# Will this change to a Trainium2 kernel pass its check?

The kernel runs 3 model parts in a row (falcon3, mt5d, qwen306) on the 8 cores of one Trainium2 chip. It is written with Tile and Bass and kept as a source tree under src/, which a build step joins into one file. The check builds it, runs it in the instruction-level simulator with the race detector on, and compares the outputs with a reference. The source before the change passes.

## The change

~~~diff
--- a/src/mt5d/attention.py
+++ b/src/mt5d/attention.py
@@ -57,12 +57,10 @@
         pt = env.ps.tile([128, n, 128], BF16, banks[slot % 2], "pt")
         for k in range(n):
             transpose(env, pt[:, k, 0 : b.width], p[:, slot, k * 128 : (k + 1) * 128], rows=b.width)
-        at, cut = slot * n, (n + 1) // 2
-        nc.vector.tensor_copy(ptb[:, at : at + cut, :], pt[:, 0:cut, 0 : b.width])
-        if cut < n:
-            nc.scalar.copy(ptb[:, at + cut : at + n, :], pt[:, cut:n, 0 : b.width])
+        copy = nc.scalar.copy if slot % 2 else nc.vector.tensor_copy
+        copy(ptb[:, slot * n : slot * n + n, :], pt[:, :, 0 : b.width])
         yield 0.05 + 0.06 * n, 0
-    yield 0, 0.3 + 0.07 * n
+    yield 0, 0.2 + 0.08 * n
     mix = env.ps.tile([128, 3, 128], F32, banks[2], "mix")
     for h, (tile, _) in enumerate(c.HEADS):
         if b.slots == 1 and h == 1:
@@ -75,7 +73,7 @@
     out = sb[f"m_mix{i}_{b.name}"]
     second = mix[64:128, 0, 64 : 64 + b.w] if b.slots == 1 else mix[64:128, 1, 0 : b.w]
     nc.vector.tensor_copy(out[0:64, 0, :], mix[0:64, 0, 0 : b.w])
-    nc.scalar.copy(out[64:128, 0, :], second)
+    nc.vector.tensor_copy(out[64:128, 0, :], second)
     nc.vector.tensor_copy(out[64:128, 1, :], mix[64:128, 2, 0 : b.w])
     exchange.gather(env, f"m{i}_{b.name}", out[:].rearrange("p m t -> p (m t)"))
     env.weaver.signal(f"m{i}_{b.name}", 6.0 if b.split else 4.0)
--- a/src/qwen306/attention.py
+++ b/src/qwen306/attention.py
@@ -35,10 +35,10 @@
     q = turned[:, 0:32].rearrange("p (g c b) -> p c b g", g=2, c=4)
     for b in range(4):
         nc.vector.tensor_scalar(blocks[:, :, b, 2 * b : 2 * b + 2], q[:, :, b, :], c.SCALE, None, ALU.mult)
-    nc.scalar.copy(sb["q_kx"][:], turned[:, 32:48])
+    nc.vector.tensor_copy(sb["q_kx"][:], turned[:, 32:48])
     full = sb["q_qf"][:, :, 0:8].rearrange("p c (b g) -> p c b g", g=2)
-    nc.scalar.activation(full, q, ACT.Copy, scale=c.SCALE)
-    yield 0.2, 1.2
+    nc.vector.tensor_scalar(full, q, c.SCALE, None, ALU.mult)
+    yield 0.2, 0.9
 def attend(env, bank):
     nc, sb = env.nc, env.sb
     s = env.ps.tile([128, 1024], F32, bank, "s")
@@ -55,8 +55,7 @@
     for k in range(5):
         n = 128 if k < 4 else c.B
         transpose(env, pt[0:n, k, :], sb["q_p"][:, k * 128 : k * 128 + n])
-    nc.vector.tensor_copy(sb["q_pt"][:, 0:2, :], pt[:, 0:2, :])
-    nc.scalar.copy(sb["q_pt"][:, 2:4, :], pt[:, 2:4, :])
+    nc.vector.tensor_copy(sb["q_pt"][:, 0:4, :], pt[:, 0:4, :])
     nc.vector.tensor_copy(sb["q_pt"][0 : c.B, 4, :], pt[0 : c.B, 4, :])
     yield 0.5, 0.5
     mix = env.ps.tile([128, 4, 16, 2], F32, bank + 1, "mix")
--- a/src/qwen306/cache.py
+++ b/src/qwen306/cache.py
@@ -30,8 +30,8 @@
         for i in range(2):
             for s in range(c.ST):
                 transpose(env, ps[:, i, s, :], sb[f"q_kn{b // 4}"][:, b % 4 + i, s, :])
-        for i, copy in enumerate((nc.vector.tensor_copy, nc.scalar.copy)):
-            copy(sb[f"q_kT{b // 8}"][:, b % 8 + i, :], ps[:, i].rearrange("p s e -> p (s e)"))
+        copy = nc.scalar.copy if b % 4 else nc.vector.tensor_copy
+        copy(sb[f"q_kT{b // 8}"][:, b % 8 : b % 8 + 2, :], ps[:].rearrange("p b s e -> p b (s e)"))
         yield 8 * 0.07, 2.4
     env.weaver.signal("keys")
 
~~~

## Review

The change moves PSUM evacuation copies between the scalar and vector engines in mt5d/attention.py, qwen306/attention.py and qwen306/cache.py, and alters yield costs. This listing asks which files make up src, so that PSUM placement and tile allocation can be located.

~~~text
$ wc -l src/*
    1 src/NAME
  206 src/build.py
   54 src/common/arena.py
   27 src/common/consts.py
   41 src/common/env.py
   35 src/common/exchange.py
   30 src/common/gains.py
   27 src/common/gate.py
   29 src/common/norm.py
   13 src/common/pe.py
   39 src/common/rehearsal.py
   30 src/common/shards.py
   24 src/common/softmax.py
   34 src/common/stream.py
   60 src/common/weave.py
   27 src/falcon3/attention.py
   14 src/falcon3/config.py
   65 src/falcon3/ffn.py
   25 src/falcon3/oproj.py
   38 src/falcon3/output.py
   95 src/falcon3/plan.py
   55 src/falcon3/prep.py
   36 src/falcon3/qkv.py
   68 src/falcon3/tasks.py
    6 src/main.py
  136 src/mt5d/attention.py
   24 src/mt5d/config.py
   57 src/mt5d/ffn.py
   30 src/mt5d/memory.py
   75 src/mt5d/plan.py
   16 src/mt5d/prepare.py
   75 src/mt5d/tasks.py
   70 src/qwen306/attention.py
   44 src/qwen306/blocks.py
   36 src/qwen306/cache.py
    8 src/qwen306/config.py
   63 src/qwen306/plan.py
   30 src/qwen306/tasks.py
   71 src/schedule.py
 1814 total
~~~

The listing showed 39 files, with src/common/arena.py and src/schedule.py among the shared machinery. This read asks how src/mt5d/attention.py writes and reads pt, ptb, mix and the m_mix tile whose copies the change moves.

~~~text
$ cat -n src/mt5d/attention.py | sed -n '1,80p'
1	from concourse import mybir
2	from src.common import exchange, gains
3	from src.common.arena import BF16, F32
4	from src.common.norm import begin_norm, norm
5	from src.common.pe import cost, mm_group, transpose
6	from src.common.softmax import masked_softmax, softmax
7	from src.mt5d import config as c
8	ALU = mybir.AluOpType
9	def begin_normed(env, b, x, gain, lo, hi):
10	    tmp = {name: env.sb[f"m_{name}_{b.name}"][:, lo:hi, :] for name in ("sq", "xg")}
11	    begin_norm(env, x[:, lo:hi, :], gains.of(env, gain)[:, lo:hi], hi - lo, b.n, tmp)
12	def normed(env, b, bank):
13	    tmp = {name: env.sb[f"m_{name}_{b.name}"][:] for name in ("sq", "xg", "r")}
14	    yield from norm(env, env.sb[f"m_h_{b.name}"][:], c.K, b.n, c.D, tmp, bank)
15	def query_groups(env, b, w, out):
16	    own = env.ds(env.half_pe * b.w, b.w) if b.split else slice(0, b.n)
17	    for m, at in enumerate(c.TILES):
18	        mm_group(env.nc, out[:, m, :], [(env.sb[w][:, k, at : at + 128], env.sb[f"m_h_{b.name}"][:, k, own]) for k in range(c.K)])
19	def take_queries(env, b, ps):
20	    env.nc.vector.tensor_scalar(env.sb[f"m_q_{b.name}"][:, :, 0 : b.w], ps, c.SCALE, None, ALU.mult)
21	def project_self(env, b, banks):
22	    nc, sb = env.nc, env.sb
23	    h = sb[f"m_h_{b.name}"]
24	    q = env.ps.tile([128, 2, b.w], F32, banks[0], "q")
25	    query_groups(env, b, "m_wq", q)
26	    k = env.ps.tile([128, 2, b.n], F32, banks[1], "k")
27	    for m, at in enumerate(c.TILES):
28	        mm_group(nc, k[:, m, :], [(sb["m_wk"][:, j, at : at + 128], h[:, j, :]) for j in range(c.K)])
29	    take_queries(env, b, q[:])
30	    nc.scalar.copy(sb[f"m_k_{b.name}"][:], k[:])
31	    pv = env.ps.tile([128, 2, c.HW], F32, banks[2], "v")
32	    for i, (t, n) in enumerate(b.tiles):
33	        mm_group(nc, pv[0:n, i, :], [(h[:, j, t : t + n], sb["m_wv"][:, j, :]) for j in range(c.K)])
34	        nc.vector.tensor_copy(sb[f"m_v_{b.name}"][0:n, i, :], pv[0:n, i, :])
35	    return cost(12, b.w) + cost(12, b.n) + cost(6 * len(b.tiles), c.HW)
36	def scores(env, b, keys, n, banks):
37	    views = {}
38	    if b.slots == 1:
39	        tile = env.ps.tile([128, n], F32, banks[0], "s")
40	        views[0], starts, of = tile, (0, 0, 0), (0, 0, 0)
41	    else:
42	        views[0] = env.ps.tile([b.w, n], F32, banks[0], "s")
43	        views[1] = env.ps.tile([b.w, 2 * n], F32, banks[1], "s")
44	        starts, of = (0, 0, n), (0, 1, 1)
45	    for h, (tile, at) in enumerate(c.HEADS):
46	        _, row, rows = b.rows[h]
47	        q, lo, hi = env.sb[f"m_q_{b.name}"][at : at + 64, tile, 0:rows], starts[h], starts[h] + n
48	        cuts = [lo] + [x for x in (512, 1024) if lo < x < hi] + [hi]
49	        for x, y in zip(cuts, cuts[1:]):
50	            out = views[of[h]][row : row + rows, x:y]
51	            env.nc.tensor.matmul(out, lhsT=q, rhs=keys[at : at + 64, tile, x - lo : y - lo], start=True, stop=True)
52	    return [views[of[s]][:, starts[s] : starts[s] + n] for s in range(b.slots)]
53	def mixed(env, b, i, p, v, banks):
54	    nc, sb = env.nc, env.sb
55	    n, ptb = len(v), sb[f"m_pt_{b.name}"]
56	    for slot in range(b.slots):
57	        pt = env.ps.tile([128, n, 128], BF16, banks[slot % 2], "pt")
58	        for k in range(n):
59	            transpose(env, pt[:, k, 0 : b.width], p[:, slot, k * 128 : (k + 1) * 128], rows=b.width)
60	        at, cut = slot * n, (n + 1) // 2
61	        nc.vector.tensor_copy(ptb[:, at : at + cut, :], pt[:, 0:cut, 0 : b.width])
62	        if cut < n:
63	            nc.scalar.copy(ptb[:, at + cut : at + n, :], pt[:, cut:n, 0 : b.width])
64	        yield 0.05 + 0.06 * n, 0
65	    yield 0, 0.3 + 0.07 * n
66	    mix = env.ps.tile([128, 3, 128], F32, banks[2], "mix")
67	    for h, (tile, _) in enumerate(c.HEADS):
68	        if b.slots == 1 and h == 1:
69	            continue
70	        slot, row, rows = b.rows[h]
71	        cols = slice(0, 128) if b.slots == 1 and h == 0 else slice(row, row + rows)
72	        at = c.TILES[tile]
73	        pairs = [(v[k][:, at : at + 128], ptb[:, slot * n + k, cols]) for k in range(n)]
74	        mm_group(nc, mix[:, h, 0 : cols.stop - cols.start], pairs)
75	    out = sb[f"m_mix{i}_{b.name}"]
76	    second = mix[64:128, 0, 64 : 64 + b.w] if b.slots == 1 else mix[64:128, 1, 0 : b.w]
77	    nc.vector.tensor_copy(out[0:64, 0, :], mix[0:64, 0, 0 : b.w])
78	    nc.scalar.copy(out[64:128, 0, :], second)
79	    nc.vector.tensor_copy(out[64:128, 1, :], mix[64:128, 2, 0 : b.w])
80	    exchange.gather(env, f"m{i}_{b.name}", out[:].rearrange("p m t -> p (m t)"))
~~~

The listing named src/qwen306/attention.py with 70 lines. This read asks which tiles the moved copies of q_kx, q_qf and q_pt read and write, and in which PSUM banks turned, s, pt and mix lie.

~~~text
$ cat -n src/qwen306/attention.py | sed -n '1,70p'
1	from concourse import mybir
2	from src.common import gains
3	from src.common.arena import BF16, F32
4	from src.common.norm import begin_norm, inv_rms, norm
5	from src.common.pe import cost, mm_group, transpose
6	from src.common.softmax import softmax
7	from src.qwen306 import config as c
8	ALU = mybir.AluOpType
9	ACT = mybir.ActivationFunctionType
10	def normed(env, x, gain, bank):
11	    tmp = {name: env.sb["q_" + name][:] for name in ("sq", "xg", "r")}
12	    begin_norm(env, x, gains.of(env, gain), c.K, c.B, tmp)
13	    yield 0, 0.4
14	    yield from norm(env, env.sb["q_h"][:], c.K, c.B, c.D, tmp, bank)
15	def project(env, bank):
16	    nc, sb = env.nc, env.sb
17	    yield "loaded:q_wv"
18	    ps = env.ps.tile([128, 512], F32, bank, "qkv")
19	    for i, (w, at) in enumerate((("q_wq", 0), ("q_wq", 128), ("q_wk", 0))):
20	        mm_group(nc, ps[:, i * 16 : i * 16 + 16], [(sb[w][:, k, at : at + 128], sb["q_h"][:, k, :]) for k in range(c.K)])
21	    mm_group(nc, ps[0:16, 128:256], [(sb["q_h"][:, k, :], sb["q_wv"][:, k, :]) for k in range(c.K)])
22	    nc.scalar.activation(sb["q_sq3"][:], ps[:, 0:48], ACT.Square)
23	    nc.vector.tensor_copy(sb["q_vn"][:], ps[0:16, 128:256])
24	    yield cost(24, 16) + cost(8, 128), 0.4
25	    sums = env.ps.tile([128, 48], F32, bank + 1, "sums")
26	    nc.tensor.matmul(sums[:], lhsT=sb["ones32"][:], rhs=sb["q_sq3"][:], start=True, stop=True)
27	    r = sb["q_r3"]
28	    inv_rms(env, r[:], sums[:], c.HEAD)
29	    for name, cols in (("qwen306_g_qn", slice(0, 32)), ("qwen306_g_kn", slice(32, 48))):
30	        nc.vector.scalar_tensor_tensor(sb["q_qk"][:, cols], ps[:, cols], gains.of(env, name), r[:, cols], ALU.mult, ALU.mult)
31	    yield 0.3, 1.2
32	    turned = env.ps.tile([128, 48], F32, bank, "turned")
33	    nc.tensor.matmul(turned[:], lhsT=sb["q_rope"][:], rhs=sb["q_qk"][:], start=True, stop=True)
34	    blocks = sb["q_qb"][:].rearrange("p (c b) n -> p c b n", b=4)
35	    q = turned[:, 0:32].rearrange("p (g c b) -> p c b g", g=2, c=4)
36	    for b in range(4):
37	        nc.vector.tensor_scalar(blocks[:, :, b, 2 * b : 2 * b + 2], q[:, :, b, :], c.SCALE, None, ALU.mult)
38	    nc.scalar.copy(sb["q_kx"][:], turned[:, 32:48])
39	    full = sb["q_qf"][:, :, 0:8].rearrange("p c (b g) -> p c b g", g=2)
40	    nc.scalar.activation(full, q, ACT.Copy, scale=c.SCALE)
41	    yield 0.2, 1.2
42	def attend(env, bank):
43	    nc, sb = env.nc, env.sb
44	    s = env.ps.tile([128, 1024], F32, bank, "s")
45	    for b in range(c.B):
46	        rows = slice(b // 4 * 32, b // 4 * 32 + 32)
47	        nc.tensor.matmul(s[rows, 0 : c.PAST], lhsT=sb["q_qb"][:, b, :], rhs=sb[f"q_kT{b // 8}"][:, b % 8, :], start=b % 4 == 0, stop=b % 4 == 3)
48	    new = s[:, c.PAST : c.COLS]
49	    nc.tensor.matmul(new, lhsT=sb["q_qf"][:].rearrange("p c n -> p (c n)"), rhs=sb["q_kx"][:], start=True, stop=False)
50	    nc.tensor.matmul(new, lhsT=sb["q_maskT"][:], rhs=sb["ident"][0 : c.B, 0 : c.B], start=False, stop=True)
51	    yield 2.4, 0.2
52	    yield from softmax(env, [(sb["q_p"][:], s[:, 0 : c.COLS], sb["q_stat"][:])], c.COLS)
53	    yield "loaded:q_v3"
54	    pt = env.ps.tile([128, 5, 128], BF16, bank, "pt")
55	    for k in range(5):
56	        n = 128 if k < 4 else c.B
57	        transpose(env, pt[0:n, k, :], sb["q_p"][:, k * 128 : k * 128 + n])
58	    nc.vector.tensor_copy(sb["q_pt"][:, 0:2, :], pt[:, 0:2, :])
59	    nc.scalar.copy(sb["q_pt"][:, 2:4, :], pt[:, 2:4, :])
60	    nc.vector.tensor_copy(sb["q_pt"][0 : c.B, 4, :], pt[0 : c.B, 4, :])
61	    yield 0.5, 0.5
62	    mix = env.ps.tile([128, 4, 16, 2], F32, bank + 1, "mix")
63	    nc.tensor.matmul(mix[:].rearrange("p c b g -> p (c b g)"), lhsT=sb["q_vn"][:], rhs=sb["q_pt"][0 : c.B, 4, :], start=True, stop=False)
64	    for b in range(c.B):
65	        at = b // 4 * 32 + b % 4 * 2
66	        for k in range(c.ST):
67	            last = b == c.B - 1 and k == c.ST - 1
68	            nc.tensor.matmul(mix[:, b // 4, b % 4, :], lhsT=sb[f"q_v{b // 4}"][:, b % 4, k, :], rhs=sb["q_pt"][:, k, at : at + 2], start=False, stop=last)
69	    nc.vector.tensor_copy(sb["q_mix"][:].rearrange("p g (c b) -> p c b g", c=4), mix[:, :, 0:4, :])
70	    yield 2.0, 0.3
~~~

The listing named src/qwen306/cache.py with 36 lines. This read asks what shape and bank ps has, how b runs in the loop, and whether the slice b % 8 to b % 8 + 2 stays inside the q_kT tile.

~~~text
$ cat -n src/qwen306/cache.py | sed -n '1,36p'
1	from concourse import mybir
2	from src.common import consts, gains
3	from src.common.arena import BF16
4	from src.common.pe import transpose
5	from src.qwen306 import config as c
6	ALU = mybir.AluOpType
7	def prepare(env):
8	    nc, sb = env.nc, env.sb
9	    rot = sb["q_rot"][:]
10	    consts.diagonal(nc, rot, 128, -1.0, ahead=-64)
11	    nc.gpsimd.affine_select(out=rot, in_=rot, pattern=[[-1, 128]], compare_op=ALU.not_equal, fill=1.0, base=64, channel_multiplier=1)
12	    nc.gpsimd.memset(sb["q_maskT"][:], 0.0)
13	    nc.gpsimd.affine_select(
14	        out=sb["q_maskT"][:], in_=sb["q_maskT"][:], pattern=[[-4, 4], [-1, 16], [0, 2]],
15	        compare_op=ALU.is_equal, fill=consts.OFF, base=0, channel_multiplier=1,
16	    )
17	    nc.gpsimd.memset(sb["q_qb"][:], 0.0)
18	    nc.gpsimd.memset(sb["q_qf"][:], 0.0)
19	def rope_matrix(env):
20	    nc, sb = env.nc, env.sb
21	    cos, sin = gains.of(env, "qwen306_cos"), gains.of(env, "qwen306_sin")
22	    nc.vector.tensor_scalar(sb["q_rot"][:], sb["q_rot"][:], sin, None, ALU.mult)
23	    nc.vector.scalar_tensor_tensor(sb["q_rope"][:], sb["ident32"][:], cos, sb["q_rot"][:], ALU.mult, ALU.add)
24	def keys(env, bank):
25	    nc, sb = env.nc, env.sb
26	    for b in range(0, c.B, 2):
27	        yield f"loaded:q_kn{b // 4}"
28	        yield f"bank:{bank}"
29	        ps = env.ps.tile([128, 2, c.ST, 128], BF16, bank, "kT")
30	        for i in range(2):
31	            for s in range(c.ST):
32	                transpose(env, ps[:, i, s, :], sb[f"q_kn{b // 4}"][:, b % 4 + i, s, :])
33	        for i, copy in enumerate((nc.vector.tensor_copy, nc.scalar.copy)):
34	            copy(sb[f"q_kT{b // 8}"][:, b % 8 + i, :], ps[:, i].rearrange("p s e -> p (s e)"))
35	        yield 8 * 0.07, 2.4
36	    env.weaver.signal("keys")
~~~

The three reads showed copies covering the same elements as before. Hazards to settle: PSUM bank reuse, SBUF arena reuse, and order across engines. How does src/common/env.py allocate env.ps tiles?

~~~text
$ cat -n src/common/env.py | sed -n '1,41p'
1	from concourse import bass
2	from src.common.arena import Arena, Banks, place
3	from src.common.exchange import GROUPS, Exchanges
4	from src.common.rehearsal import Blank, Recorder
5	from src.common.stream import Stream
6	from src.common.weave import Weaver
7	class Env:
8	    def __init__(self, tc, ins, outs, sb, ps, sizes):
9	        self.tc, self.nc, self.ins, self.outs, self.sb, self.ps, self.sizes = tc, tc.nc, ins, outs, sb, ps, sizes
10	        self.weaver = Weaver(self)
11	        self.stream = Stream(self)
12	    def begin(self, step):
13	        self.sb.step = step
14	    def lend(self, src):
15	        if isinstance(src, Blank):
16	            self.sb.lent.add(src.buffer)
17	    def ds(self, start, n):
18	        return start if isinstance(start, Blank) else bass.ds(start, n)
19	    def ranks(self):
20	        self.pid_dve = self.nc.vector.partition_id()
21	        self.half_dve = self.pid_dve % 2
22	        self.pid_pool = self.nc.gpsimd.partition_id()
23	    def rank_pe(self):
24	        self.half_pe = self.nc.tensor.partition_id() % 2
25	    def play(self, cc, declared, play):
26	        self.exchanges = Exchanges(self, cc, declared)
27	        play(self)
28	        return self.weaver.log, self.exchanges.taken
29	def perform(tc, ins, outs, bufs, declared, play):
30	    recorder = Recorder(bufs)
31	    env = Env(Blank(), Blank(), Blank(), recorder, Blank(), recorder.sizes)
32	    for name in declared:
33	        recorder[name]
34	    log, sems = env.play(Blank(), declared, play)
35	    clock = [0.0] + [at for at, _, _ in log]
36	    plan = place(bufs, recorder.spans, clock, recorder.lent, env.stream.loaded)
37	    with tc.tile_pool(name="arena", bufs=1) as sbuf, tc.psum_pool(name="banks", bufs=1) as psum:
38	        env = Env(tc, ins, outs, Arena(sbuf, plan), Banks(psum), {name: b.bytes for name, b in plan.items()})
39	        free = [env.sb[name][:] for name in declared]
40	        with tc.collective(replica_groups=GROUPS, shared_outs=free, sems=sems) as cc:
41	            assert env.play(cc, declared, play) == (log, sems), "the schedule differs from its rehearsal"
~~~

The three reads named sb tiles such as q_kT, q_kn, q_qf and m_mix without showing where they lie. This read asks how src/common/arena.py places SBUF and PSUM tiles and what decides when the bytes of one pass to another.

~~~text
$ cat -n src/common/arena.py | sed -n '1,54p'
1	from concourse import mybir
2	SBUF_BYTES = 207 * 1024
3	BANK = 2048
4	F32, BF16 = mybir.dt.float32, mybir.dt.bfloat16
5	WIDTH = {F32: 4, BF16: 2}
6	class Buf:
7	    def __init__(self, name, shape, dtype):
8	        self.name, self.shape, self.dtype = name, list(shape), dtype
9	        size = WIDTH[dtype]
10	        for n in shape[1:]:
11	            size *= n
12	        self.bytes = -(-size // 32) * 32
13	        self.offset = self.first = self.last = self.since = self.until = self.margin = None
14	def solve(bufs, slack=0.0):
15	    placed = []
16	    def apart(a, b):
17	        first, then = (a, b) if a.last < b.first else (b, a)
18	        margin = first.margin if first.margin > 5 else first.margin * slack
19	        return first.last < then.first and first.until + margin <= then.since
20	    for b in sorted(bufs, key=lambda b: (-b.bytes, b.first)):
21	        at = 0
22	        for o in sorted((o for o in placed if not apart(o, b)), key=lambda o: o.offset):
23	            if at + b.bytes <= o.offset:
24	                break
25	            at = max(at, o.offset + o.bytes)
26	        b.offset = at
27	        placed.append(b)
28	    return max(b.offset + b.bytes for b in placed)
29	def place(bufs, spans, clock, lent, loaded):
30	    used = [b for b in bufs if b.name in spans]
31	    for b in used:
32	        b.first, b.last = spans[b.name]
33	        b.since, b.until = clock[b.first], clock[b.last]
34	        b.margin = 12.0 if b.name in lent else 3.0
35	        if b.name in loaded:
36	            b.margin = 0.0
37	    for slack in (1.5, 1.0, 0.6, 0.3, 0.0):
38	        if solve(used, slack) <= SBUF_BYTES:
39	            return {b.name: b for b in used}
40	    raise AssertionError(f"SBUF plan needs {solve(used)} of {SBUF_BYTES} bytes")
41	class Arena:
42	    def __init__(self, pool, plan):
43	        self.pool, self.plan, self.tiles = pool, plan, {}
44	    def __getitem__(self, name):
45	        if name not in self.tiles:
46	            b = self.plan[name]
47	            self.tiles[name] = self.pool.tile(b.shape, b.dtype, name=name, offset=b.offset)
48	        return self.tiles[name]
49	class Banks:
50	    def __init__(self, pool):
51	        self.pool, self.count = pool, 0
52	    def tile(self, shape, dtype, bank, name="ps"):
53	        self.count += 1
54	        return self.pool.tile(list(shape), dtype, name=f"{name}_{self.count}", offset=bank * BANK)
~~~

The mt5d read showed mixed and scores taking a banks list. This read asks which tasks src/schedule.py lists and which banks it hands them.

~~~text
$ cat -n src/schedule.py | sed -n '1,71p'
1	from src.common import consts, env as environment, exchange, gains
2	from src.falcon3 import config as f
3	from src.falcon3 import ffn, output
4	from src.falcon3 import plan as f_plan
5	from src.falcon3 import tasks as f_tasks
6	from src.mt5d import config as m
7	from src.mt5d import memory, prepare
8	from src.mt5d import plan as m_plan
9	from src.mt5d import tasks as m_tasks
10	from src.qwen306 import cache
11	from src.qwen306 import plan as q_plan
12	from src.qwen306 import tasks as q_tasks
13	URGENT = ("front", "project0", "hidden_a", "short", "whole", "qwen306")
14	DECLARED = ("f_mixall0", "f_mixall1", "f_xall0", "f_xall1")
15	def all_bufs():
16	    return consts.bufs() + gains.bufs() + f_plan.bufs() + m_plan.bufs() + q_plan.bufs()
17	def early(env):
18	    for b in m.BLOCKS.values():
19	        prepare.mask(env, b)
20	    cache.prepare(env)
21	def first_block(env):
22	    yield "hidden_a"
23	    exchange.open(env, "first", "m_firstall")
24	    open_part(env, 0)
25	    def send(env):
26	        m_tasks.send_first(env)
27	        m_tasks.send_part(env, 0)
28	    yield from ffn.down_part(env, f.BLOCKS[0], send)
29	def second_block(env):
30	    yield "hidden_a"
31	    open_part(env, 1)
32	    yield from ffn.down_part(env, f.BLOCKS[1], lambda env: m_tasks.send_part(env, 1))
33	def open_part(env, i):
34	    name, _ = m.PARTS[i]
35	    exchange.open(env, name, f"m_{name}all")
36	    exchange.open(env, f"got:{name}", f"m_{name}got")
37	def keys(env):
38	    yield "sent:m0_s"
39	    yield "loaded:q_kn0"
40	    cache.rope_matrix(env)
41	    yield from cache.keys(env, 2)
42	def play(env):
43	    m_plan.window_loads(env)
44	    f_plan.loads(env)
45	    m_plan.loads(env)
46	    q_plan.loads(env)
47	    a, b = f.BLOCKS
48	    env.weaver.run([
49	        ("front", f_tasks.front(env, early)),
50	        ("project0", f_tasks.project(env, 0)),
51	        ("hidden_a", ffn.hidden_part(env, a)),
52	        ("project1", f_tasks.project(env, 1)),
53	        ("hidden_b", ffn.hidden_part(env, b, grain=8)),
54	        ("down_a", first_block(env)),
55	        ("whole", m_tasks.block(env, m.BLOCKS["w"], (0, 3, 1))),
56	        ("short", m_tasks.short(env, (6, 7, 6))),
57	        ("residual", m_tasks.residual(env)),
58	        ("most", m_tasks.add_part(env, 0, 5)),
59	        ("down_b", second_block(env)),
60	        ("rest", m_tasks.add_part(env, 1, 5)),
61	        ("reduce_a", output.reduce(env, a, "sent:m0_s")),
62	        ("qwen306", q_tasks.chain(env, 6)),
63	        ("memory", memory.task(env, 2)),
64	        ("keys", keys(env)),
65	        ("reduce_b", output.reduce(env, b, "sent:m0_w")),
66	        ("store_a", output.store(env, a)),
67	        ("store_b", output.store(env, b)),
68	    ], URGENT, (18.0, 46.0))
69	def run(tc, ins, outs):
70	    with tc.manual_schedule():
71	        environment.perform(tc, ins, outs, all_bufs(), DECLARED, play)
~~~

The change touches an m_mix tile that is handed to exchange.gather at line 80 of src/mt5d/attention.py. This read asks how src/common/exchange.py orders its send after the writers of m_mix, and which semaphores it increments or waits on.

~~~text
$ cat -n src/common/exchange.py | sed -n '1,35p'
1	from src.common.arena import F32
2	GROUPS = [list(range(8))]
3	class Exchanges:
4	    def __init__(self, env, cc, declared):
5	        self.env, self.cc, self.declared, self.taken, self.live = env, cc, declared, 0, {}
6	    def sem(self):
7	        self.taken += 1
8	        return self.cc.sems[self.taken - 1]
9	    def open(self, name, dst):
10	        out, word = self.env.sb[dst][:], None
11	        if dst not in self.declared:
12	            word = self.sem()
13	            self.cc.shared_outs = (*self.cc.shared_outs, out)
14	            signal = self.cc.remote_sem_update_broadcast(word, release=[out])
15	            self.cc.last_word = signal.ins.remote_sem_inc()
16	        self.live[name] = (dst, word, self.sem())
17	    def send(self, name, src, how, pattern):
18	        dst, word, data = self.live.pop(name)
19	        self.env.lend(src)
20	        cc, out = self.cc, self.env.sb[dst][:]
21	        if word is not None:
22	            cc.wait_inc(word, cc.last_word, block_collective=True)
23	        inc = cc.remote_dma_broadcast_einops(out, src, remote_sem=data, **{how: pattern})
24	        cc.wait_inc(data, inc, acquire=[out])
25	def open(env, name, dst):
26	    env.exchanges.open(name, dst)
27	def gather(env, name, src):
28	    env.exchanges.send(name, src, "repeat", "R p f -> S p R f")
29	def spread(env, name, src):
30	    env.exchanges.send(name, src, "rearrange", "R p (S f) -> S p R f")
31	def sum8(env, recv, rows, cols, bank, name="sum"):
32	    ps = env.ps.tile([rows, cols], F32, bank, name)
33	    for r in range(8):
34	        env.nc.tensor.matmul(ps[:], lhsT=env.sb["ident"][0:rows, 0:rows], rhs=recv[:, r, :], start=r == 0, stop=r == 7)
35	    return ps
~~~

The qwen reads named the tiles q_kn, q_kT, q_kx, q_qf and q_pt. This read asks in src/qwen306/plan.py for their shapes.

~~~text
$ cat -n src/qwen306/plan.py | sed -n '1,63p'
1	from src.common.arena import BF16, F32, Buf
2	from src.qwen306 import config as c
3	def bufs():
4	    w = [
5	        Buf("q_kT0", [128, 8, c.PAST], BF16),
6	        Buf("q_kT1", [128, 8, c.PAST], BF16),
7	        Buf("q_wq", [128, c.K, 256], BF16),
8	        Buf("q_wk", [128, c.K, 128], BF16),
9	        Buf("q_wv", [128, c.K, 128], BF16),
10	        Buf("q_wo", [128, c.G, c.D], BF16),
11	    ]
12	    for i in range(4):
13	        w += [Buf(f"q_kn{i}", [128, 4, c.ST, 128], BF16), Buf(f"q_v{i}", [128, 4, c.ST, 128], BF16)]
14	    for i in range(2):
15	        w += [Buf(f"q_wg{i}", [128, 4, c.OWN_FFN], BF16), Buf(f"q_wu{i}", [128, 4, c.OWN_FFN], BF16)]
16	        w.append(Buf(f"q_wd{i}", [128, c.KH, c.D // 2], BF16))
17	    a = [
18	        Buf("q_rot", [128, 128], F32),
19	        Buf("q_rope", [128, 128], BF16),
20	        Buf("q_maskT", [c.B, 128], BF16),
21	        Buf("q_x", [128, c.K, c.B], BF16),
22	        Buf("q_h", [128, c.K, c.B], BF16),
23	        Buf("q_sq", [128, c.K, c.B], BF16),
24	        Buf("q_xg", [128, c.K, c.B], F32),
25	        Buf("q_r", [128, c.B], F32),
26	        Buf("q_r3", [128, 48], F32),
27	        Buf("q_sq3", [128, 48], F32),
28	        Buf("q_qk", [128, 48], BF16),
29	        Buf("q_vn", [c.B, 128], BF16),
30	        Buf("q_kx", [128, c.B], BF16),
31	        Buf("q_qb", [128, c.B, 32], BF16),
32	        Buf("q_qf", [128, 4, 32], BF16),
33	        Buf("q_stat", [128, 3], F32),
34	        Buf("q_p", [128, c.COLS], BF16),
35	        Buf("q_pt", [128, 5, 128], BF16),
36	        Buf("q_mix", [128, c.G, c.B], BF16),
37	        Buf("q_x1", [128, c.K, c.B], F32),
38	        Buf("q_th", [128, c.KH, c.B], F32),
39	        Buf("q_hid", [128, c.KH, c.B], BF16),
40	        Buf("q_y2", [128, c.K, c.B], BF16),
41	        Buf("q_out", [c.B, c.D], BF16),
42	    ]
43	    for i in range(2):
44	        a += [Buf(f"q_send{i}", [128, c.K, c.B], BF16), Buf(f"q_recv{i}", [128, 8, c.K * c.B], BF16)]
45	    return w + a
46	def loads(env):
47	    add, ins = env.stream.add, env.ins
48	    for i in range(4):
49	        add(f"q_kn{i}", cache(ins["qwen306_k_past"])[:, i * 4 : i * 4 + 4], "burst0")
50	    for buf, name in (("q_wq", "w_q"), ("q_wk", "w_k"), ("q_wv", "w_v")):
51	        add(buf, tiles(ins, name), "burst1")
52	    for i in range(4):
53	        add(f"q_v{i}", cache(ins["qwen306_v_past"])[:, i * 4 : i * 4 + 4], f"burst{1 + i // 2}")
54	    add("q_wo", tiles(ins, "w_o"), "burst2")
55	    for i in range(2):
56	        add(f"q_wg{i}", tiles(ins, "w_gate")[:, i * 4 : i * 4 + 4, :], "burst3")
57	        add(f"q_wu{i}", tiles(ins, "w_up")[:, i * 4 : i * 4 + 4, :], "burst3")
58	    for i in range(2):
59	        add(f"q_wd{i}", tiles(ins, "w_down")[:, :, i * 512 : i * 512 + 512], "burst3")
60	def tiles(ins, name):
61	    return ins["qwen306_" + name].rearrange("(k p) n -> p k n", p=128)
62	def cache(past):
63	    return past.rearrange("b o (p s) e -> p (b o) s e", s=c.ST)
~~~

PSUM banks are fixed and tiles may outlive a yield. The question of memory reuse may be answered in prose. This grep asks which docs pages describe tiles at fixed offsets, slot release, manual scheduling and the refusal of cyclic orders.

~~~text
$ grep -rnE 'manual_schedule|offset=|overlap|wait_inc|block_collective|deadlock' docs
(library or docs, not printed)
~~~

The Tile page at docs/trainium-docs/programming-models/02-tile.md, lines 48 to 65, was pointed to for tiles at fixed offsets. This read asks what happens to an older tile that is still to be read when a later overlapping tile is written, and which waits are added.

~~~text
$ cat -n docs/trainium-docs/programming-models/02-tile.md | sed -n '44,74p'
(library or docs, not printed)
~~~

The shapes of pt, ptb and kT depend on constants not yet shown. This read asks in src/mt5d/config.py for slots, width, w, rows and SK of each block, so that slot counts and bank extents can be worked out.

~~~text
$ cat -n src/mt5d/config.py | sed -n '1,24p'
1	D, HEAD, FFN, S = 768, 64, 2048, 640
2	K = D // 128
3	G = 4
4	HW = 192
5	TILES = (0, 64)
6	HEADS = ((0, 0), (0, 64), (1, 64))
7	OWN_FFN = FFN // 8
8	SCALE = 0.125
9	SK = S // 128
10	class Block:
11	    def __init__(self, name, n, w, rows, x0):
12	        self.name, self.n, self.w, self.rows, self.x0 = name, n, w, rows, x0
13	        self.split = w < n
14	        self.slots = 1 + rows[-1][0]
15	        self.width = 128 if self.slots == 1 else w
16	        self.tiles = [(t, min(128, n - t)) for t in range(0, n, 128)]
17	        self.pad = 128 * len(self.tiles)
18	        self.part = n // 8
19	        self.groups = ((0, 2), (2, 4), (4, 6)) if self.split else ((0, 6),)
20	PARTS = (("most", 128), ("rest", 64))
21	BLOCKS = {
22	    "s": Block("s", 16, 16, ((0, 0, 64), (0, 64, 32), (0, 96, 32)), "m_x0_s"),
23	    "w": Block("w", 192, 96, ((0, 0, 96), (1, 0, 96), (2, 0, 96)), "m_x0_w"),
24	}
~~~

Where tiles are placed with offset=, a first write waits for the last use of earlier-written tiles on its bytes (02-tile.md, line 48). src/common/arena.py placed SBUF from first and last steps plus clock margins, so altered yields can move offsets. Will the changed kernel pass?

## Verdict

1. The change moves PSUM copies between Vector and Scalar and lowers estimates in yields: 0.3 + 0.07n to 0.2 + 0.08n in mt5d, 1.2 to 0.9 in qwen306.
2. Coverage: pt slices 0:cut and cut:n become 0:n; q_pt slices 0:2 and 2:4 become 0:4. In cache.py b is even, so b % 8 + 2 is at most 8, the second extent of q_kT. Each of these copies covers the elements that the old ones covered.
3. PSUM: before and after, a first write waits for the last use of earlier tiles on its bytes (02-tile.md, line 48). In mixed, pt of slot 2 returns to bank 0 after the Vector copy of slot 0; pt of slot 1 is read by Scalar. Each follows in program order. The kT tile is written and read inside one step on bank 2. Short uses banks 6 and 7.
4. Sends: gather follows the m_mix writers, now Vector. Line 22 of exchange.py waits for the word before the send; line 24 acquires the arrival.
5. SBUF: perform rehearses again with the new clock; arena.py line 19 requires last < first before two tiles may share bytes, so the waits for reused bytes point backwards.
6. Open: whether the moved clock still fits 207 * 1024 bytes, and whether a lent source is ordered beyond the margin 12.0. The shifts are at most 0.3 per yield, so the moved clock likely still fits. The kernel likely passes.

Forecast: passes.

## The check

~~~text
tile_stack_falcon3_mt5d_qwen306.py: 37 modules, 1643 lines
Relative error of output 0 in the simulator: 4.362e-03
Relative error of output 1 in the simulator: 7.371e-03
Relative error of output 2 in the simulator: 7.183e-03
1 passed
~~~

## What the pass rests on

The check passed, with relative errors 4.362e-03, 7.371e-03 and 7.183e-03. The trace order of the m_mix copies before the gather is a candidate for what the change rests on. This read asks how lines 52 to 81 of src/mt5d/attention.py now stand, in particular which engine writes each part of out.

~~~text
$ cat -n src/mt5d/attention.py | sed -n '52,81p'
52	    return [views[of[s]][:, starts[s] : starts[s] + n] for s in range(b.slots)]
53	def mixed(env, b, i, p, v, banks):
54	    nc, sb = env.nc, env.sb
55	    n, ptb = len(v), sb[f"m_pt_{b.name}"]
56	    for slot in range(b.slots):
57	        pt = env.ps.tile([128, n, 128], BF16, banks[slot % 2], "pt")
58	        for k in range(n):
59	            transpose(env, pt[:, k, 0 : b.width], p[:, slot, k * 128 : (k + 1) * 128], rows=b.width)
60	        copy = nc.scalar.copy if slot % 2 else nc.vector.tensor_copy
61	        copy(ptb[:, slot * n : slot * n + n, :], pt[:, :, 0 : b.width])
62	        yield 0.05 + 0.06 * n, 0
63	    yield 0, 0.2 + 0.08 * n
64	    mix = env.ps.tile([128, 3, 128], F32, banks[2], "mix")
65	    for h, (tile, _) in enumerate(c.HEADS):
66	        if b.slots == 1 and h == 1:
67	            continue
68	        slot, row, rows = b.rows[h]
69	        cols = slice(0, 128) if b.slots == 1 and h == 0 else slice(row, row + rows)
70	        at = c.TILES[tile]
71	        pairs = [(v[k][:, at : at + 128], ptb[:, slot * n + k, cols]) for k in range(n)]
72	        mm_group(nc, mix[:, h, 0 : cols.stop - cols.start], pairs)
73	    out = sb[f"m_mix{i}_{b.name}"]
74	    second = mix[64:128, 0, 64 : 64 + b.w] if b.slots == 1 else mix[64:128, 1, 0 : b.w]
75	    nc.vector.tensor_copy(out[0:64, 0, :], mix[0:64, 0, 0 : b.w])
76	    nc.vector.tensor_copy(out[64:128, 0, :], second)
77	    nc.vector.tensor_copy(out[64:128, 1, :], mix[64:128, 2, 0 : b.w])
78	    exchange.gather(env, f"m{i}_{b.name}", out[:].rearrange("p m t -> p (m t)"))
79	    env.weaver.signal(f"m{i}_{b.name}", 6.0 if b.split else 4.0)
80	    env.weaver.signal(f"sent:m{i}_{b.name}")
81	    yield cost(3 * n, b.w), 0
~~~

The reads so far did not show what a send does with a source that is partly unwritten. This grep asks where the library reports reads of uninitialized or conflicting bytes.

~~~text
$ grep -rnE 'potentially conflicting with|read.*uninitialized|uninitialized.*read' lib/concourse
(library or docs, not printed)
~~~

Lines 75 to 77 fill three of the four parts of out, all on Vector, before the gather at line 78; the library grep showed a check of uninitialized reads on by default. This read asks whether prepare.zeros in src/mt5d/prepare.py writes m_mix beforehand, which decides what an early send would carry.

~~~text
$ cat -n src/mt5d/prepare.py | sed -n '1,16p'
1	from src.common import consts
2	from src.mt5d import config as c
3	def mask(env, b):
4	    nc, sb = env.nc, env.sb
5	    t = sb[f"m_mask_{b.name}"]
6	    more = b.w if b.split else 0
7	    nc.gpsimd.memset(t[:], 0.0)
8	    for start, n in sorted({(row, n) for _, row, n in b.rows}):
9	        rows = t[start : start + n, :]
10	        nc.gpsimd.affine_select(
11	            out=rows, in_=rows, pattern=[[-1, b.n + more]], compare_op=consts.ALU.is_ge, fill=consts.OFF,
12	            base=more, channel_multiplier=1,
13	        )
14	def zeros(env, b):
15	    for name in ("m_q_", "m_v_", "m_ps_", "m_mix0_", "m_mix1_"):
16	        env.nc.gpsimd.memset(env.sb[name + b.name][:], 0.0)
~~~

prepare.zeros clears both m_mix tiles on Pool, so a send ahead of a copy would carry zeros rather than unwritten bytes. The open point is a copy that follows the send. This read at lib/concourse/bass.py, line 811, asks what guards the source.

~~~text
$ cat -n lib/concourse/bass.py | sed -n '811,870p'
(library or docs, not printed)
~~~

The source of a send may also be discussed in prose. This grep of docs asks whether a later write to the source of a remote broadcast waits for the send to have read it, or must be ordered by the kernel.

~~~text
$ grep -rnE 'remote_dma_broadcast.*source|source.*(remote_dma|send|local_sem)|local_sem' docs/trainium-docs/programming-models
(library or docs, not printed)
~~~

Those bass.py lines forward the source and local_sem and did not show what guards the source; the docs line, 02-tile.md line 319, spoke of barriers and of sends with local_sem, and did not settle it. Line 24 of src/common/exchange.py acquires the arrival for the destination. What does the check report if the gather is traced ahead of the copy of second, which the change moved to Vector?

The copy of second at line 76 of src/mt5d/attention.py, now on Vector, is safe because it is traced before the gather at line 78, so the send of m_mix reads it after the write. With the gather traced first, nothing asks the send to wait for that copy. prepare.zeros has cleared m_mix, so the send should carry zeros for partitions 64 to 128 of part 0 to all 8 cores, and the attention of one head of each core's m_mix should be missing from the sums, giving wrong values.

~~~diff
--- a/src/mt5d/attention.py
+++ b/src/mt5d/attention.py
@@ -73,9 +73,9 @@
     out = sb[f"m_mix{i}_{b.name}"]
     second = mix[64:128, 0, 64 : 64 + b.w] if b.slots == 1 else mix[64:128, 1, 0 : b.w]
     nc.vector.tensor_copy(out[0:64, 0, :], mix[0:64, 0, 0 : b.w])
-    nc.vector.tensor_copy(out[64:128, 0, :], second)
     nc.vector.tensor_copy(out[64:128, 1, :], mix[64:128, 2, 0 : b.w])
     exchange.gather(env, f"m{i}_{b.name}", out[:].rearrange("p m t -> p (m t)"))
+    nc.vector.tensor_copy(out[64:128, 0, :], second)
     env.weaver.signal(f"m{i}_{b.name}", 6.0 if b.split else 4.0)
     env.weaver.signal(f"sent:m{i}_{b.name}")
     yield cost(3 * n, b.w), 0
~~~

Wrong values: the kernel likely builds and runs, output 0 stays near 4.362e-03, and outputs 1 and 2 miss the reference because one head of m_mix is sent as zeros.

~~~text
tile_stack_falcon3_mt5d_qwen306.py: 37 modules, 1643 lines
Relative error of output 0 in the simulator: 4.362e-03
Relative error of output 1 in the simulator: 3.376e-01
Relative error of output 2 in the simulator: 3.948e-01
E   AssertionError: relative error 3.375524e-01 > 2e-2 in output 1
E   assert 0.33755235571368203 < 0.02
1 failed
~~~

## Why

In mixed of src/mt5d/attention.py the changed copies fill the same elements of ptb and m_mix as before, and the three copies into m_mix still precede exchange.gather, which is handed the whole tile. The run with one copy traced behind the gather bears this order out: output 1 rose from 7.371e-03 to 3.376e-01 and output 2 from 7.183e-03 to 3.948e-01; output 0 stayed at 4.362e-03. That send likely carried the zeros of prepare.zeros; the sent bytes were not printed. The runs do not isolate the engine moves, the PSUM reuse of pt, the copies in src/qwen306 or the SBUF plan.

In these runs, m_mix gathered after its three copies gave outputs within tolerance, and m_mix gathered ahead of one of them gave wrong values in outputs 1 and 2.

Read before the verdict: src/mt5d/attention.py:1-80, src/qwen306/attention.py:1-70, src/qwen306/cache.py:1-36, src/common/env.py:1-41, src/common/arena.py:1-54, src/schedule.py:1-71, src/common/exchange.py:1-35, src/qwen306/plan.py:1-63, docs/trainium-docs/programming-models/02-tile.md:44-74, src/mt5d/config.py:1-24.
